# Will this change to a Trainium2 kernel pass its check?

The kernel runs 3 model parts in a row (qwen306, citri, f5) on the 8 cores of one Trainium2 chip. It is written with Tile and Bass and kept as a source tree under src/, which a build step joins into one file. The check builds it, runs it in the instruction-level simulator with the race detector on, and compares the outputs with a reference. The source before the change passes.

## The change

~~~diff
--- a/src/citri/gate.py
+++ b/src/citri/gate.py
@@ -18,8 +18,9 @@
     n = COLS[b]
     with Section(k, f"citri_gate{b}") as s:
         y = [biased(k, s, b, half) for half in range(2)]
-        s.sp.need(y[0])
-        k.stream.pump(s, fill)
+        if fill:
+            s.sp.need(y[0])
+            k.stream.pump(s, fill)
         half = s.dve(nc.vector.tensor_scalar(out=t["lsh"][:, b, :], in0=c.span(f"ls{b}"), scalar1=0.5, scalar2=None, op0=ALU.mult))
         if b == 0:
             y = [blank_outside(k, s, y[i], 3 * i) for i in range(2)]
--- a/src/citri/mix.py
+++ b/src/citri/mix.py
@@ -11,8 +11,7 @@
     for i in range(10 * part, 10 * part + 10):
         m = s.dve(k.nc.vector.tensor_scalar(out=k.t[f"dg{b}"][:, i, :], in0=k.consts.ident[:], scalar1=k.consts.col(f"taps{b}", i), scalar2=None, op0=ALU.mult))
     s.ends_at(m, k.t[f"dg{b}"], k.consts.cols[1], k.consts.ident)
-def mix(k, b, x):
-    block(k, b)
+def sums(k, x):
     x.all_gather((k.t["parts"][:], k.t["part"][:], "R p f -> S p R f"))
 def y_of(k, b, i, n):
     at = (COLS[b] + 1) * (i // 3)
--- a/src/citri/output.py
+++ b/src/citri/output.py
@@ -3,13 +3,16 @@
 from src.citri.config import CT
 from src.common.mm import turn_blocks
 from src.common.order import Section
+from src.qwen306.config import PIECES
 ACT = mybir.ActivationFunctionType
 def own_rows(k):
-    nc, t, c, ar, y0 = k.nc, k.t, k.consts, k.arena, k.q["y0all"]
+    nc, t, c, ar = k.nc, k.t, k.consts, k.arena
     with Section(k, "own_rows") as s:
         turned = s.pe(turn_blocks(s, ar.bank16(6), [t["y1T"][:, i, :] for i in range(CT)]))
-        m = s.act(nc.scalar.copy(y0[:, 0], k.q["y0n"][:]))
-        s.ends_at(m, y0, k.q["y0n"])
+        for i, (c0, c1) in enumerate(PIECES):
+            m = s.act(nc.scalar.copy(k.q[f"y0all{i}"][:, 0], k.q["y0n"][:, c0:c1]))
+            s.ends_at(m, k.q[f"y0all{i}"])
+        s.ends_at(m, k.q["y0n"])
         s.act.need(turned)
         m = s.act(nc.scalar.copy(t["y1all"][0:88, 0], ar.bank16(6)[0:88, 0:768]))
         nc.scalar.preload_act_table(ACT.Exp)
--- a/src/citri/plan.py
+++ b/src/citri/plan.py
@@ -30,7 +30,7 @@
     "diag": (21440, [P, 92], F32),
     "y1T": (21824, [P, 6, 88], BF16),
 }
-IN_RING = {"y1all": (54528, [P, 8, 768], BF16)}
+IN_RING = {"y1all": (33024, [P, 8, 768], BF16)}
 ELSEWHERE = {"cup12": WORK + 36864, "cdown10": WORK + 43008}
 def loads(ins):
     def cut(k):
--- a/src/common/exchange.py
+++ b/src/common/exchange.py
@@ -38,11 +38,13 @@
     def to_zero(self, *moves, sem=0):
         for arm, rank, route in self.arms():
             if not rank:
-                self.cc.wait_entry_barrier(synchronizes=[out[:, 1:] for out, _ in moves])
-            for got, (out, src) in zip(self.cc.sems[sem:], moves):
+                self.cc.wait_entry_barrier(synchronizes=[out[:, 1:] for move in moves for out, _ in move])
+            for got, move in zip(self.cc.sems[sem:], moves):
                 if rank:
-                    self.cc.remote_dma(out[:, rank], src, remote_sem=got, **route(0))
+                    for out, src in move:
+                        self.cc.remote_dma(out[:, rank], src, remote_sem=got, **route(0))
                 else:
                     peers = [logical_to_physical_core_id(arm.logical + r, arm.node_id_4) for r in range(1, 8)]
-                    self.cc.wait_inc(got, sum(route(0, frm=p)["dma_engine_mask"].bit_count() for p in peers), acquire=[out[:, 1:]])
+                    inc = sum(route(0, frm=p)["dma_engine_mask"].bit_count() for p in peers)
+                    self.cc.wait_inc(got, inc * len(move), acquire=[out[:, 1:] for out, _ in move])
 
--- a/src/qwen306/config.py
+++ b/src/qwen306/config.py
@@ -8,4 +8,5 @@
 SCALE = 0.088388348
 A_TILES, B_TILES = (3, 4, 5, 6), (7, 0, 1, 2)
 WARM = 6
+PIECES = (0, 384), (384, 768), (768, 1024)
 
--- a/src/qwen306/output.py
+++ b/src/qwen306/output.py
@@ -1,8 +1,13 @@
 from src.common import kit
+from src.qwen306.config import B_TILES, PIECES
+def rows(k, lo, hi):
+    return [(k.q[f"y0all{i}"][lo:hi], k.q["y0n"][lo:hi, c0:c1]) for i, (c0, c1) in enumerate(PIECES)]
 def store(k):
-    nc, y, out = k.nc, k.q["y0all"], k.outs[0]
+    nc, out = k.nc, k.outs[0]
     with k.tc.If(k.rank(kit.SP) == 0):
-        nc.sync.dma_start(out=out[384:896, :].rearrange("(r t) d -> t r d", t=64), in_=y[0:64])
-        for j, tile in enumerate((7, 0, 1, 2)):
-            nc.sync.dma_start(out=out[128 * tile : 128 * tile + 128, :].rearrange("(r t) d -> t r d", t=16), in_=y[64 + 16 * j : 80 + 16 * j])
+        for i, (c0, c1) in enumerate(PIECES):
+            y = k.q[f"y0all{i}"]
+            nc.sync.dma_start(out=out[384:896, c0:c1].rearrange("(r t) d -> t r d", t=64), in_=y[0:64])
+            for j, tile in enumerate(B_TILES):
+                nc.sync.dma_start(out=out[128 * tile : 128 * tile + 128, c0:c1].rearrange("(r t) d -> t r d", t=16), in_=y[64 + 16 * j : 80 + 16 * j])
 
--- a/src/qwen306/plan.py
+++ b/src/qwen306/plan.py
@@ -1,5 +1,5 @@
 from src.common.arena import BF16, F32, P
-from src.qwen306.config import GROUPS
+from src.qwen306.config import GROUPS, PIECES
 QKV = (("q", 0, 256), ("k", 256, 128), ("v", 384, 128))
 TABLE = {
     **{f"xin{i}": (2048 * i, [P, 1024], BF16) for i in range(8)},
@@ -40,7 +40,7 @@
     "y0T": (31232, [P, 8, 128], BF16),
     "y0n": (33280, [P, 1024], BF16),
 }
-IN_RING = {"y0all": (33024, [P, 8, 1024], BF16)}
+IN_RING = {f"y0all{i}": (at, [P, 8, c1 - c0], BF16) for i, (at, (c0, c1)) in enumerate(zip((54784, 60928, 122368), PIECES))}
 def loads(ins):
     def cut(k):
         return lambda t: t[:].rearrange("p (k n) -> p k n", k=k)
--- a/src/schedule.py
+++ b/src/schedule.py
@@ -2,7 +2,7 @@
 from src.citri import halo
 from src.citri import plan as cplan
 from src.citri.gate import gate
-from src.citri.mix import mix
+from src.citri.mix import block, sums
 from src.common.arena import KEEP
 from src.common.exchange import exchange
 from src.common.kit import ACT, DVE, SP
@@ -53,33 +53,36 @@
 def citri(k):
     t, f = k.t, k.f
     with exchange(k, t["parts"][:]) as x:
-        mix(k, 0, x)
-    gate(k, 0, "fup2", lambda s: setup.condition(k, s))
+        block(k, 0)
+        sums(k, x)
+    gate(k, 0, "fup3", lambda s: setup.condition(k, s))
     mod = (f["mod"][:].rearrange("p (r f) -> p r f", r=8), f["modS"][:], "R p f -> S p R f")
     entry = [(f[f"hA{i}"][:].rearrange("p r k t -> p r (k t)"), f[f"hS{i}"][:].rearrange("p k t -> p (k t)"), "R p f -> S p R f") for i in range(2)]
     entry.append((f["rsA"][:], f["rsS"][:], "R p f -> S p R f"))
-    with exchange(k, t["parts"][:], *(out for out, _, _ in (mod, *entry)), sems=5) as x:
+    y0 = [qwen_output.rows(k, lo, lo + 64) for lo in (0, 64)]
+    with exchange(k, t["parts"][:], *(out for out, _, _ in (mod, *entry)), *(out[:, 1:] for half in y0 for out, _ in half), sems=7) as x:
         x.all_gather(mod, sem=1)
-        mix(k, 1, x)
-        gate(k, 1, "fdown0", lambda s: setup.prepare(k, s), lambda s, i, ready: setup.mean(k, s, i, ready))
+        block(k, 1)
+        x.to_zero(y0[0], sem=5)
+        sums(k, x)
+        x.to_zero(y0[1], sem=6)
+        gate(k, 1, None, lambda s: setup.prepare(k, s), lambda s, i, ready: setup.mean(k, s, i, ready))
         f5_attention.centre(k)
         x.gather_each(*entry[:2], sem=2)
         f5_attention.norm(k)
         x.gather_each(entry[2], sem=4, wait=True)
         citri_output.own_rows(k)
 def f5(k):
-    f = k.f
-    y1, y0a, y0b = ((y, y[:, 0]) for y in (k.t["y1all"][0:88], k.q["y0all"][0:64], k.q["y0all"][64:128]))
-    with exchange(k, f["mA"][:], y1[0][:, 1:], y0a[0][:, 1:], sems=3) as x:
-        x.to_zero(y1, y0a, sem=1)
+    f, y1 = k.f, k.t["y1all"][0:88]
+    with exchange(k, f["mA"][:], y1[:, 1:], sems=2) as x:
+        x.to_zero([(y1, y1[:, 0])], sem=1)
         f5_attention.attention(k)
         x.all_to_all([(f["mA"][:], f["mS"][:])], "R p S t -> S p R t")
     parts = [(f[f"y2all{i}"][:], f[f"y2all{i}"][:, 0]) for i in range(PARTS)]
-    with exchange(k, y0b[0][:, 1:], *(out[:, 1:] for out, _ in parts), stream="out", sems=1 + PARTS) as x:
-        x.to_zero(y0b)
+    with exchange(k, *(out[:, 1:] for out, _ in parts), stream="out", sems=PARTS) as x:
         f5_mlp.mlp(k)
         citri_output.store(k)
         qwen_output.store(k)
-        x.to_zero(*parts, sem=1)
+        x.to_zero(*([part] for part in parts))
     f5_output.store(k)
 
~~~

## Review

No result is in yet; the change moves y0 gathers into the second citri exchange and relocates y1all and y0all. What order of sections and exchanges does src/schedule.py hold before the change?

~~~text
$ cat -n src/schedule.py | sed -n '1,80p'
1	from src.citri import output as citri_output
2	from src.citri import halo
3	from src.citri import plan as cplan
4	from src.citri.gate import gate
5	from src.citri.mix import mix
6	from src.common.arena import KEEP
7	from src.common.exchange import exchange
8	from src.common.kit import ACT, DVE, SP
9	from src.f5 import attention as f5_attention
10	from src.f5 import mlp as f5_mlp
11	from src.f5 import output as f5_output
12	from src.f5 import plan as fplan
13	from src.f5 import setup
14	from src.f5.config import PARTS
15	from src.qwen306 import mlp as qmlp
16	from src.qwen306 import output as qwen_output
17	from src.qwen306 import plan as qplan
18	from src.qwen306.attention import Woven
19	from src.qwen306.oproj import own_x
20	from src.qwen306.start import start, vectors
21	def plans(k):
22	    plan = k.arena.plan
23	    k.q = plan(qplan.TABLE, "q") | plan(qplan.IN_RING, "q", 0)
24	    k.t = plan(cplan.TABLE, "c") | plan(cplan.IN_RING, "c", 0)
25	    k.f = plan(fplan.TABLE, "f") | plan(fplan.KEPT, "f", KEEP)
26	    k.stream.plan(qplan.loads(k.ins))
27	    k.stream.plan(cplan.loads(k.ins), cplan.ELSEWHERE)
28	    k.stream.plan(fplan.loads(k.ins))
29	def run(k):
30	    plans(k)
31	    qwen(k)
32	    citri(k)
33	    f5(k)
34	def qwen(k):
35	    q = k.q
36	    start(k)
37	    own_x(k)
38	    k.stream.fill("down2")
39	    vectors(k)
40	    k.stream.fill("cup00")
41	    woven = Woven(k)
42	    for half, stage in (("B", woven.first), ("A", woven.rest)):
43	        with exchange(k, q[f"mixR{half}"][:]) as x:
44	            stage()
45	            x.all_to_all([tuple(q[f"mix{side}{half}"][:].rearrange("p r h t -> p r (h t)") for side in "RS")], "R p S f -> S p R f")
46	    for engines in ((DVE,), (SP, ACT)):
47	        k.rank(*engines)
48	    qmlp.own_pass(k)
49	    with exchange(k, q["partR0"][:], q["partR1"][:], k.t["eA"][:], sems=3) as x:
50	        qmlp.partner_pass(k, x)
51	        qmlp.finish(k, "fwo0")
52	        halo.gather(k, x, 2)
53	def citri(k):
54	    t, f = k.t, k.f
55	    with exchange(k, t["parts"][:]) as x:
56	        mix(k, 0, x)
57	    gate(k, 0, "fup2", lambda s: setup.condition(k, s))
58	    mod = (f["mod"][:].rearrange("p (r f) -> p r f", r=8), f["modS"][:], "R p f -> S p R f")
59	    entry = [(f[f"hA{i}"][:].rearrange("p r k t -> p r (k t)"), f[f"hS{i}"][:].rearrange("p k t -> p (k t)"), "R p f -> S p R f") for i in range(2)]
60	    entry.append((f["rsA"][:], f["rsS"][:], "R p f -> S p R f"))
61	    with exchange(k, t["parts"][:], *(out for out, _, _ in (mod, *entry)), sems=5) as x:
62	        x.all_gather(mod, sem=1)
63	        mix(k, 1, x)
64	        gate(k, 1, "fdown0", lambda s: setup.prepare(k, s), lambda s, i, ready: setup.mean(k, s, i, ready))
65	        f5_attention.centre(k)
66	        x.gather_each(*entry[:2], sem=2)
67	        f5_attention.norm(k)
68	        x.gather_each(entry[2], sem=4, wait=True)
69	        citri_output.own_rows(k)
70	def f5(k):
71	    f = k.f
72	    y1, y0a, y0b = ((y, y[:, 0]) for y in (k.t["y1all"][0:88], k.q["y0all"][0:64], k.q["y0all"][64:128]))
73	    with exchange(k, f["mA"][:], y1[0][:, 1:], y0a[0][:, 1:], sems=3) as x:
74	        x.to_zero(y1, y0a, sem=1)
75	        f5_attention.attention(k)
76	        x.all_to_all([(f["mA"][:], f["mS"][:])], "R p S t -> S p R t")
77	    parts = [(f[f"y2all{i}"][:], f[f"y2all{i}"][:, 0]) for i in range(PARTS)]
78	    with exchange(k, y0b[0][:, 1:], *(out[:, 1:] for out, _ in parts), stream="out", sems=1 + PARTS) as x:
79	        x.to_zero(y0b)
80	        f5_mlp.mlp(k)
~~~

The file shows the order: the exchange with sems=5 at line 61 holds gate 1, centre, norm and own_rows, and y0all goes out only in f5. How does src/common/exchange.py acquire and wait?

~~~text
$ cat -n src/common/exchange.py | sed -n '1,80p'
1	from contextlib import contextmanager
2	from concourse import mybir
3	from concourse.replica_groups import CoreAddress, get_dma_mask_from_physical, logical_to_physical_core_id
4	ALL = [list(range(8))]
5	@contextmanager
6	def exchange(k, *outs, stream=None, sems=1):
7	    with k.tc.collective(replica_groups=ALL, shared_outs=list(outs), sems=sems, stream=stream, alternate_barrier_sems=True) as cc:
8	        yield Group(k, cc)
9	class Group:
10	    def __init__(self, k, cc):
11	        self.k, self.cc = k, cc
12	    def all_to_all(self, pairs, pattern, sem=0):
13	        inc = sum(self.cc.remote_dma_broadcast_einops(out, src, remote_sem=self.cc.sems[sem], rearrange=pattern) for out, src in pairs)
14	        self.cc.wait_inc(self.cc.sems[sem], inc, acquire=[out for out, _ in pairs])
15	    def all_gather(self, *moves, sem=0):
16	        inc = sum(self.cc.remote_dma_broadcast_einops(out, src, remote_sem=self.cc.sems[sem], repeat=pattern) for out, src, pattern in moves)
17	        self.cc.wait_inc(self.cc.sems[sem], inc, acquire=[out for out, _, _ in moves])
18	    def gather_each(self, *moves, sem=0, wait=False):
19	        for got, (out, src, pattern) in zip(self.cc.sems[sem:], moves):
20	            inc = self.cc.remote_dma_broadcast_einops(out, src, remote_sem=got, repeat=pattern)
21	            self.cc.wait_inc(got, inc, acquire=[out], block_collective=wait and out is moves[-1][0])
22	    def arms(self):
23	        for arm in self.k.tc.SwitchCoreId([mybir.EngineType.Pool]):
24	            rank, me = arm.logical % 8, arm.pa.phys
25	            def route(to, frm=me, arm=arm, rank=rank):
26	                phys = logical_to_physical_core_id(arm.logical - rank + to, arm.node_id_4)
27	                at = CoreAddress.from_physical(phys)
28	                return dict(pid=at.pnc, routing_id=at.rid, dma_engine_mask=get_dma_mask_from_physical(frm, phys))
29	            yield arm, rank, route
30	    def to_partner(self, *moves):
31	        for _, rank, route in self.arms():
32	            way = route(rank ^ 1)
33	            for sem, (out, src) in zip(self.cc.sems, moves):
34	                self.cc.remote_dma(out, src, remote_sem=sem, **way)
35	            got = way["dma_engine_mask"].bit_count()
36	        for sem, (out, _) in zip(self.cc.sems, moves):
37	            self.cc.wait_inc(sem, got, acquire=[out])
38	    def to_zero(self, *moves, sem=0):
39	        for arm, rank, route in self.arms():
40	            if not rank:
41	                self.cc.wait_entry_barrier(synchronizes=[out[:, 1:] for out, _ in moves])
42	            for got, (out, src) in zip(self.cc.sems[sem:], moves):
43	                if rank:
44	                    self.cc.remote_dma(out[:, rank], src, remote_sem=got, **route(0))
45	                else:
46	                    peers = [logical_to_physical_core_id(arm.logical + r, arm.node_id_4) for r in range(1, 8)]
47	                    self.cc.wait_inc(got, sum(route(0, frm=p)["dma_engine_mask"].bit_count() for p in peers), acquire=[out[:, 1:]])
~~~

The exchange code shows that to_zero calls wait_entry_barrier in the rank-0 arm alone; memory placement is still open. How does src/common/arena.py turn the offsets of the plans into addresses?

~~~text
$ cat -n src/common/arena.py | sed -n '1,29p'
1	from concourse import mybir
2	BF16, F32 = mybir.dt.bfloat16, mybir.dt.float32
3	P = 128
4	RING = 126 * 1024
5	KEEP = RING
6	WORK = KEEP + 8192
7	TOTAL = 207 * 1024
8	class Arena:
9	    def __init__(self, nc, stack):
10	        self.nc = nc
11	        self.base = (nc.sbuf_base + 31) // 32 * 32
12	        stack.enter_context(nc.sbuf_tensor("arena", [P, TOTAL], mybir.dt.uint8))
13	        self.placed = {}
14	        self.warm = self.at("warm", [P, 512], BF16, KEEP + 4480)
15	        self.psum = [nc.alloc_psum_tensor(f"pair{i}", [P, 1024], F32) for i in range(4)]
16	    def at(self, name, shape, dtype, offset):
17	        size = 4 if dtype == F32 else 2
18	        for n in shape[1:]:
19	            size *= n
20	        assert offset + size <= TOTAL, (name, offset, size)
21	        t = self.nc.alloc_sbuf_tensor_at(name, list(shape), dtype, offset=self.base + offset)
22	        self.placed[name] = t
23	        return t
24	    def plan(self, table, prefix, base=WORK):
25	        return {n: self.at(f"{prefix}_{n}", shape, dtype, base + off) for n, (off, shape, dtype) in table.items()}
26	    def bank(self, i):
27	        return self.psum[i // 2][:, (i % 2) * 512 : (i % 2 + 1) * 512]
28	    def bank16(self, i):
29	        return self.bank(i).bitcast(BF16)
~~~

Which tiles of src/qwen306/plan.py lie at 54784 to 67072 and at 122368 upward?

~~~text
$ cat -n src/qwen306/plan.py | sed -n '1,57p'
1	from src.common.arena import BF16, F32, P
2	from src.qwen306.config import GROUPS
3	QKV = (("q", 0, 256), ("k", 256, 128), ("v", 384, 128))
4	TABLE = {
5	    **{f"xin{i}": (2048 * i, [P, 1024], BF16) for i in range(8)},
6	    "xT": (66048, [P, 4, 8, 128], BF16),
7	    "ropeA": (20480, [P, 8, 2, 128], BF16),
8	    "ropeB": (24576, [P, 8, 2, 128], BF16),
9	    "cos": (32768, [P, 8, 64], BF16),
10	    "sin": (33792, [P, 8, 64], BF16),
11	    "gain": (35840, [P, 256], BF16),
12	    "ga16": (36352, [P, 8], BF16),
13	    "ga": (36384, [P, 8], F32),
14	    "qk": (36864, [P, 2, 384], BF16),
15	    "t1": (38400, [P, 2, 384], BF16),
16	    "t2": (39936, [P, 2, 384], BF16),
17	    "rop": (41472, [P, 2, 384], BF16),
18	    "junkx0": (43008, [P, 1024], BF16),
19	    "junkx1": (16384, [P, 1024], BF16),
20	    "junk": (28672, [P, 2, 384], BF16),
21	    "stat": (45056, [P, 128], F32),
22	    "qkT": (45568, [P, 3, 1024], BF16),
23	    "V": (51712, [P, 8, 128], BF16),
24	    **{f"prob{i}": (4096 * i, [P, 2, 1024], BF16) for i in range(2)},
25	    "probT": (8192, [P, 2, 2048], BF16),
26	    **{f"mix{side}{half}": (at, [P, 8, 2, 64], BF16)
27	       for side, half, at in (("S", "A", 53760), ("S", "B", 55808), ("R", "A", 57856), ("R", "B", 59904))},
28	    "xo": (61952, [P, 1024], BF16),
29	    "xoT": (64000, [P, 8, 128], BF16),
30	    "x2T": (0, [P, 8, 128], F32),
31	    "sqT": (16384, [P, 8, 128], BF16),
32	    "h2T": (18432, [P, 8, 128], BF16),
33	    "hidO": (20480, [P, 12, 128], BF16),
34	    "hidP": (23552, [P, 12, 128], BF16),
35	    "h2P": (8576, [P, 8, 128], BF16),
36	    "h2S": (14720, [P, 8, 128], BF16),
37	    **{f"part{side}{i}": (at + 3072 * i, [P, (6, 2)[i], 128], F32) for side, at in (("S", 10624), ("R", 70144)) for i in range(2)},
38	    "sil": (26624, [P, 2, 512], F32),
39	    "rb": (30720, [P, 128], F32),
40	    "y0T": (31232, [P, 8, 128], BF16),
41	    "y0n": (33280, [P, 1024], BF16),
42	}
43	IN_RING = {"y0all": (33024, [P, 8, 1024], BF16)}
44	def loads(ins):
45	    def cut(k):
46	        return lambda t: t[:].rearrange("p (k n) -> p k n", k=k)
47	    def rows(w):
48	        return w.rearrange("(k p) n -> p k n", p=P)
49	    out = [(f"w{w}", 8 * n, [(cut(8), ins[f"qwen306_w_{w}"].rearrange("(p k) n -> p k n", k=8))]) for w, _, n in QKV]
50	    for j in range(4):
51	        out.append((f"wo{j}", 4096, [(cut(4), rows(ins["qwen306_w_o"][512 * j : 512 * (j + 1), :]))]))
52	    for j in range(GROUPS):
53	        for w in ("gate", "up"):
54	            out.append((f"{w}{j}", 4096, [(cut(8), rows(ins[f"qwen306_w_{w}"][:, 512 * j : 512 * (j + 1)]))]))
55	    for j in range(GROUPS):
56	        out.append((f"down{j}", 4096, [(cut(4), rows(ins["qwen306_w_down"][512 * j : 512 * (j + 1), :]))]))
57	    return out
~~~

Which tiles of src/citri/plan.py lie in the moved ranges?

~~~text
$ cat -n src/citri/plan.py | sed -n '1,50p'
1	from src.citri.config import EDGE
2	from src.common.arena import BF16, F32, P, WORK
3	TABLE = {
4	    "dg0": (53760, [P, 30, 128], BF16),
5	    "dg1": (61440, [P, 30, 128], BF16),
6	    "xc0": (4096, [P, 6, 96], BF16),
7	    **{f"xc1{i}": (5248 + 192 * i, [P, 96], BF16) for i in range(6)},
8	    "eS": (6400, [P, 2, EDGE], BF16),
9	    "eA": (49152, [P, 12, 2, EDGE], BF16),
10	    "pre0": (8576, [P, 4, 92], F32),
11	    "cen": (10784, [P, 6, 92], F32),
12	    "sq": (35328, [P, 6, 128], BF16),
13	    "pre1": (14112, [P, 4, 92], F32),
14	    "bias": (15616, [P, 12], F32),
15	    "mean": (15680, [P, 92], F32),
16	    "rstd": (10048, [P, 92], F32),
17	    "h": (70080, [P, 6, 94], BF16),
18	    "hid": (71264, [P, 12, 94], BF16),
19	    "yb": (16384, [P, 6, 92], F32),
20	    "x1": (18592, [P, 6, 92], F32),
21	    "sums": (20800, [P, 3, 12], F32),
22	    "part": (20992, [P, 6], F32),
23	    "parts": (21024, [P, 8, 6], F32),
24	    "pool": (21216, [P, 6], F32),
25	    "pool16": (21248, [P, 6], BF16),
26	    "z16": (21280, [P, 1], BF16),
27	    "gate": (21312, [P, 6], F32),
28	    "lsh": (21344, [P, 2, 6], F32),
29	    "rs": (21408, [P, 1], F32),
30	    "diag": (21440, [P, 92], F32),
31	    "y1T": (21824, [P, 6, 88], BF16),
32	}
33	IN_RING = {"y1all": (54528, [P, 8, 768], BF16)}
34	ELSEWHERE = {"cup12": WORK + 36864, "cdown10": WORK + 43008}
35	def loads(ins):
36	    def cut(k):
37	        return lambda t: t[:, 0:3072].rearrange("p (k n) -> p k n", k=k)
38	    def rows(w):
39	        return w.rearrange("(k p) n -> p k n", p=P)
40	    out = []
41	    for b in (0, 1):
42	        for j in range(3):
43	            out.append((f"cup{b}{j}", 3072, [(cut(6), rows(ins[f"citri_w_up{b}"][:, 512 * j : 512 * (j + 1)]))]))
44	        for j in range(3):
45	            out.append((f"cdown{b}{j}", 3072, [(cut(4), rows(ins[f"citri_w_down{b}"][512 * j : 512 * (j + 1), :]))]))
46	        out.append((f"cse{b}", 1344, [
47	            (lambda t: t[:, 0:576].rearrange("p (k n) -> p k n", k=6), rows(ins[f"citri_w_sq{b}"])),
48	            (lambda t: t[0:96, 576:1344], ins[f"citri_w_ex{b}"][:, :]),
49	        ]))
50	    return out
~~~

The f plan shares the same memory. Which tiles of src/f5/plan.py lie in the moved ranges?

~~~text
$ cat -n src/f5/plan.py | sed -n '1,59p'
1	from src.common.arena import BF16, F32, P
2	from src.f5.config import PARTS, WIDE
3	KEPT = {
4	    "turn": (5504, [P, P], BF16),
5	    "cosT": (6144, [P, 512], BF16),
6	    "sinT": (7168, [P, 512], BF16),
7	}
8	TABLE = {
9	    "cnat": (74240, [P, 2, 4, 32], BF16),
10	    "c32": (66048, [32, 2, 512], BF16),
11	    "spread": (68096, [32, P], BF16),
12	    "th": (58880, [P, 8], F32),
13	    "sc16": (58912, [P, 8], BF16),
14	    "modS": (58944, [P, 6], F32),
15	    "mod": (58976, [P, 48], F32),
16	    "mod1": (59168, [P, 16], F32),
17	    "mb": (59232, [P, 16], F32),
18	    "bias": (59296, [P, 3], F32),
19	    "rs": (59328, [P, 1], F32),
20	    "sh16": (59360, [P, 8], BF16),
21	    "wt": (59392, [P, 384], F32),
22	    "xb": (0, [P, 8, 64], F32),
23	    "cen": (2048, [P, 8, 64], F32),
24	    "nrm": (4096, [P, 8, 64], F32),
25	    "sq": (6144, [P, 8, 64], BF16),
26	    **{f"hS{i}": (7168 + 384 * i, [P, 3, 64], BF16) for i in range(2)},
27	    "rsS": (7936, [P, 64], F32),
28	    "rsA": (2048, [P, 8, 64], F32),
29	    **{f"hA{i}": (22880 + 3072 * i, [P, 8, 3, 64], BF16) for i in range(2)},
30	    "qn": (36864, [P, 3, 512], F32),
31	    "qb": (16384, [P, 3, 512], BF16),
32	    "t1": (59392, [P, 2, 512], BF16),
33	    "t2": (61440, [P, 2, 512], BF16),
34	    "qkT": (63488, [P, 2, 512], BF16),
35	    "V": (65536, [P, 4, 128], BF16),
36	    "dg": (70912, [P, 64], F32),
37	    **{f"prob{i}": (20480 + 2048 * i, [P, 2, 512], BF16) for i in range(2)},
38	    "probT": (24576, [P, 2, 1024], BF16),
39	    "stat": (28672, [P, 32], F32),
40	    "mS": (28800, [P, 8, 64], BF16),
41	    "mA": (29824, [P, 8, 64], BF16),
42	    "x2": (30848, [P, 8, 64], F32),
43	    "h2": (66816, [P, 8, 64], BF16),
44	    "hid": (67840, [P, 16, 64], BF16),
45	    "y2T": (69888, [P, 8, 64], BF16),
46	    "x16": (71168, [P, 8, 64], BF16),
47	    **{f"y2all{i}": (36864 + 4096 * i, [64, 8, WIDE], BF16) for i in range(PARTS)},
48	}
49	def loads(ins):
50	    def cut(k, a=0, b=None):
51	        return lambda t: t[:].rearrange("p (k n) -> p k n", k=k)[:, :, a:b]
52	    def rows(w):
53	        return w.rearrange("(k p) n -> p k n", p=P)
54	    out = [(f"fmod{j}", 3072, [(cut(4), rows(ins["f5_w_mod"][512 * j : 512 * (j + 1), :]))]) for j in range(2)]
55	    out.append(("fqkv", 3072, [(cut(8, 128 * j, 128 * (j + 1)), rows(ins[f"f5_w_{n}"])) for j, n in enumerate("qkv")]))
56	    out += [(f"fwo{j}", 4096, [(cut(4), rows(ins["f5_w_o"][512 * j : 512 * (j + 1), :]))]) for j in range(2)]
57	    out += [(f"fup{j}", 4096, [(cut(8), rows(ins["f5_w_up"][:, 512 * j : 512 * (j + 1)]))]) for j in range(4)]
58	    out += [(f"fdown{j}", 4096, [(cut(4), rows(ins["f5_w_down"][512 * j : 512 * (j + 1), :]))]) for j in range(4)]
59	    return out
~~~

The stream's ring also claims memory. Where does src/common/stream.py place its loads and what does pump or fill need?

~~~text
$ cat -n src/common/stream.py | sed -n '1,48p'
1	from src.common.arena import BF16, P, RING
2	from src.common.order import Section
3	SEMS = 12
4	class Item:
5	    def __init__(self, name, cols, parts):
6	        self.name, self.cols, self.parts = name, cols, parts
7	        self.at = self.t = self.sem = self.mark = self.section = self.freed = None
8	class Stream:
9	    def __init__(self, kit):
10	        self.kit = kit
11	        self.sems = [kit.tc.alloc_semaphore(f"ring{i}") for i in range(SEMS)]
12	        self.items, self.order, self.issued, self.head = {}, [], 0, 0
13	    def plan(self, loads, elsewhere={}):
14	        for name, cols, parts in loads:
15	            self.items[name] = item = Item(name, cols, parts)
16	            item.at, item.sem = elsewhere.get(name), self.sems[len(self.order) % SEMS]
17	            if item.at is None:
18	                item.at = self.head if self.head + 2 * cols <= RING else 0
19	                self.head = item.at + (2 * cols + 31) // 32 * 32
20	            item.t = self.kit.arena.at(f"w_{name}", [P, cols], BF16, item.at)
21	            self.order.append(item)
22	    def overwritten(self, item):
23	        end = item.at + 2 * item.cols
24	        return [o for o in self.order[: self.order.index(item)] if o.at < end and item.at < o.at + 2 * o.cols]
25	    def fill(self, last):
26	        with Section(self.kit, f"stream_{last}") as s:
27	            self.pump(s, last)
28	    def pump(self, s, last, engine=None):
29	        while self.issued < len(self.order):
30	            item = self.order[self.issued]
31	            self.issued += 1
32	            for before in self.overwritten(item):
33	                assert before.freed, f"{item.name} would overwrite {before.name}, still in use"
34	                if before.freed[0] is s:
35	                    s.sp.need(before.freed[1])
36	            for view, src in item.parts:
37	                item.mark = s.dma(item.sem, view(item.t), src, engine)
38	            item.section = s
39	            s.ends_at(item.mark, item.t)
40	            if item.name == last:
41	                return item
42	    def use(self, s, name):
43	        item = self.items[name]
44	        assert item.section is not None, f"{name} is not loaded yet"
45	        return item, (item.mark if item.section is s else None)
46	    def free(self, s, name, mark):
47	        self.items[name].freed = (s, mark)
48	        s.ends_at(mark, self.items[name].t)
~~~

The arena puts ring tiles at base 0 and plan tables at WORK; stream.py lines 13 to 21 place loads one after another, so the group count shifts the addresses of the loads behind it. What is GROUPS?

~~~text
$ grep -rnE '^[A-Z_, ]+ = ' src
src/citri/mix.py:8:ALU, ACT, AX = mybir.AluOpType, mybir.ActivationFunctionType, mybir.AxisListType
src/citri/mix.py:9:BACK = 1024.0 / C
src/citri/config.py:1:C, CT = 768, 6
src/citri/config.py:2:HID, HT = 1536, 12
src/citri/config.py:3:TAPS = 5
src/citri/config.py:4:WIDE = 96
src/citri/config.py:5:COLS = (92, 88)
src/citri/config.py:6:A_AT = (2, 0)
src/citri/config.py:7:B_AT = (74, 72)
src/citri/config.py:8:POSITIONS = 640
src/citri/config.py:9:EPS = 1e-6
src/citri/config.py:10:WARM = {"halo": 7, "gelu": 8, "pool": 8, "gate": (5, 6)}
src/citri/config.py:11:EDGE = 52
src/citri/output.py:6:ACT = mybir.ActivationFunctionType
src/citri/gate.py:9:ALU, ACT, AX = mybir.AluOpType, mybir.ActivationFunctionType, mybir.AxisListType
src/citri/plan.py:3:TABLE = {
src/citri/plan.py:33:IN_RING = {"y1all": (54528, [P, 8, 768], BF16)}
src/citri/plan.py:34:ELSEWHERE = {"cup12": WORK + 36864, "cdown10": WORK + 43008}
src/main.py:4:EIGHT = ("core_a", "core_b", "hbm")
src/qwen306/config.py:1:D, TOK, HEAD, HID = 1024, 1024, 128, 3072 // 2
src/qwen306/config.py:2:TILES = TOK // 128
src/qwen306/config.py:3:KT = D // 128
src/qwen306/config.py:4:OT = 2048 // 128
src/qwen306/config.py:5:HT = HID // 128
src/qwen306/config.py:6:GROUPS = HID // 512
src/qwen306/config.py:7:EPS = 1e-6
src/qwen306/config.py:8:SCALE = 0.088388348
src/qwen306/config.py:9:A_TILES, B_TILES = (3, 4, 5, 6), (7, 0, 1, 2)
src/qwen306/config.py:10:WARM = 6
src/qwen306/mlp.py:10:ALU, ACT = mybir.AluOpType, mybir.ActivationFunctionType
src/qwen306/plan.py:3:QKV = (("q", 0, 256), ("k", 256, 128), ("v", 384, 128))
src/qwen306/plan.py:4:TABLE = {
src/qwen306/plan.py:43:IN_RING = {"y0all": (33024, [P, 8, 1024], BF16)}
src/qwen306/attention.py:5:ORDER = (0, 1, 2, 7, 3, 6, 5, 4)
src/qwen306/attention.py:6:EARLY = 3
src/qwen306/attention.py:7:BESIDE = {9: 2, 10: 2, 11: 2}
src/qwen306/attention.py:8:SPLIT = 2 * 5 + 1
src/qwen306/qkv.py:5:ALU, ACT = mybir.AluOpType, mybir.ActivationFunctionType
src/qwen306/qkv.py:6:STEPS = TILES + 4
src/qwen306/qkv.py:7:TURN_X, TURN_HEADS, PROJECT = (0, 7), 1, (2, 3, 4)
(74 lines in all)
~~~

GROUPS is 3; the stream's head puts fmod0 at 54528, fmod1 at 60672 and fqkv at 66816; new y0all1 ends at 67072, which is 256 bytes into fqkv. What do condition and prepare in src/f5/setup.py read and release?

~~~text
$ cat -n src/f5/setup.py | sed -n '1,80p'
1	from concourse import mybir
2	from src.common.mm import blocks, chain, cols, turn_blocks
3	from src.f5.config import GATE_A, GATE_M, KT, SCALE, SCALE_A, SCALE_M, SHIFT_A
4	ALU, ACT = mybir.AluOpType, mybir.ActivationFunctionType
5	def load(k, s):
6	    for j, n in enumerate(("f5_cos", "f5_sin")):
7	        m = s.dma(k.loads[2], k.f["cnat"][:, j], k.ins[n].rearrange("(i p) f -> p i f", p=128))
8	    s.ends_at(m, k.f["cnat"])
9	def tables(k, s):
10	    nc, f, ar = k.nc, k.f, k.arena
11	    a = s.pool(nc.gpsimd.memset(f["turn"][:], 0.0))
12	    b = s.pool(nc.gpsimd.memset(f["spread"][:], 0.0))
13	    s.pool.need(a, b)
14	    for odd, fill in ((1, 1.0), (0, -1.0)):
15	        half = f["turn"][:].rearrange("p (i e) -> p i e", e=2)[:, :, odd]
16	        turn = s.pool(nc.gpsimd.affine_select(out=half, in_=half, pattern=[[-2, 64]], compare_op=ALU.not_equal, fill=fill, base=odd - 1, channel_multiplier=1))
17	    wide = f["spread"][:].rearrange("p (h i e) -> p h i e", h=2, e=2)
18	    spread = s.pool(nc.gpsimd.affine_select(out=wide, in_=wide, pattern=[[0, 2], [-1, 32], [0, 2]], compare_op=ALU.not_equal, fill=1.0, base=0, channel_multiplier=1))
19	    s.dve.need(s.pe(turn_blocks(s, ar.bank16(7), [f["cnat"][:, j, i, :] for j in range(2) for i in range(4)])))
20	    m = s.dve(nc.vector.tensor_copy(f["c32"][:].rearrange("p j n -> p (j n)"), ar.bank16(7)[0:32, :]))
21	    for j, n in enumerate(("cosT", "sinT")):
22	        yield
23	        s.pe.need(m, spread)
24	        s.dve.need(s.pe(nc.tensor.matmul(ar.bank(7), f["spread"][:], f["c32"][:, j, :], start=True, stop=True)))
25	        m = s.dve(nc.vector.tensor_copy(f[n][:], ar.bank(7)))
26	    s.ends_at(turn, f["turn"])
27	    s.ends_at(m, f["spread"], f["cnat"], f["c32"], f["cosT"], f["sinT"], ar.psum[3])
28	def silu_cond(k, s):
29	    nc, f, cond = k.nc, k.f, k.consts.span("f5_cond")
30	    m = s.act(nc.scalar.activation(f["th"][:], cond, ACT.Tanh, scale=0.5))
31	    s.dve.need(m)
32	    m = s.dve(nc.vector.scalar_tensor_tensor(out=f["th"][:], in0=f["th"][:], scalar=1.0, in1=cond, op0=ALU.add, op1=ALU.mult))
33	    s.dve.need(m)
34	    m = s.dve(nc.vector.tensor_scalar(out=f["sc16"][:], in0=f["th"][:], scalar1=0.5, scalar2=None, op0=ALU.mult))
35	    s.ends_at(m, f["th"], f["sc16"], k.consts.cols[2])
36	    return m
37	def modulate(k, s, bank, ready):
38	    f = k.f
39	    s.pe.need(ready)
40	    w = [k.stream.use(s, f"fmod{j}") for j in range(2)]
41	    s.pe.need(*[loaded for _, loaded in w])
42	    for i in range(6):
43	        m = chain(s, k.arena.bank(bank)[:, i : i + 1], [(cols(blocks(w[kk // 4][0].t, 4)[:, kk % 4, :], i), f["sc16"][:, kk : kk + 1]) for kk in range(KT)])
44	    last = s.pe(m)
45	    for j in range(2):
46	        k.stream.free(s, f"fmod{j}", last)
47	    s.ends_at(last, f["sc16"])
48	    return last
49	def condition(k, s):
50	    done = modulate(k, s, 5, silu_cond(k, s))
51	    def keep():
52	        s.dve.need(done)
53	        m = s.dve(k.nc.vector.tensor_tensor(out=k.f["modS"][:], in0=k.arena.bank(5)[:, 0:6], in1=k.consts.span("f5_b_mod"), op=ALU.add))
54	        s.ends_at(m, k.f["modS"], k.consts.cols[2], k.arena.psum[2])
55	    return keep
56	def derived(k, s):
57	    nc, f, c = k.nc, k.f, k.consts
58	    for j, (scale, gate, bias) in enumerate(((SCALE_A, GATE_A, "f5_b_o"), (SCALE_M, GATE_M, "f5_b_down"))):
59	        nc.vector.tensor_scalar(out=f["mod1"][:, 8 * j : 8 * j + 8], in0=f["mod"][:, 8 * scale : 8 * scale + 8], scalar1=1.0, scalar2=None, op0=ALU.add)
60	        m = s.dve(nc.vector.tensor_tensor(out=f["mb"][:, 8 * j : 8 * j + 8], in0=f["mod"][:, 8 * gate : 8 * gate + 8], in1=c.span(bias), op=ALU.mult))
61	    s.ends_at(m, f["mod"], f["mod1"], f["mb"], c.cols[2])
62	    return m
63	def prepare(k, s):
64	    nc, f, c = k.nc, k.f, k.consts
65	    item, loaded = k.stream.use(s, "fqkv")
66	    w, acc = blocks(item.t, KT), k.arena.bank(3)
67	    sh = s.dve(nc.vector.tensor_copy(f["sh16"][:], f["mod"][:, 8 * SHIFT_A : 8 * SHIFT_A + 8]))
68	    s.pe.need(loaded, sh)
69	    for j in range(3):
70	        m = chain(s, acc[:, j : j + 1], [(cols(w[:, kk, :], j), f["sh16"][:, kk : kk + 1]) for kk in range(KT)])
71	    shifted = s.pe(m)
72	    s.dve.need(derived(k, s), shifted)
73	    for j, (n, scale) in enumerate((("q", 1.0), ("k", SCALE), ("v", 1.0))):
74	        m = s.dve(nc.vector.tensor_scalar(out=f["bias"][:, j : j + 1], in0=acc[:, j : j + 1], scalar1=c.col(f"f5_b_{n}"), scalar2=scale, op0=ALU.add, op1=ALU.mult))
75	    s.ends_at(m, f["bias"], k.arena.psum[1], c.cols[2])
76	    s.ends_at(shifted, f["sh16"], item.t)
77	def scale_weights(k, s):
78	    nc, f, m = k.nc, k.f, None
79	    item = k.stream.use(s, "fqkv")[0]
80	    w, gain = blocks(item.t, KT), lambda i: f["mod1"][:, i : i + 1]
~~~

fqkv is read by prepare (setup.py 65 to 76). What do centre, norm and attention in src/f5/attention.py read?

~~~text
$ cat -n src/f5/attention.py | sed -n '1,80p'
1	from concourse import mybir
2	from src.common.attend import Attention
3	from src.common.mm import blocks, chain, cols, turn_blocks
4	from src.common.norm import spread_rstd
5	from src.common.order import Section
6	from src.common.warm import warm
7	from src.f5.setup import scale_weights
8	from src.f5.config import EPS, KT, QT, SCALE, WARM, source
9	ALU, ACT = mybir.AluOpType, mybir.ActivationFunctionType
10	def centre(k):
11	    nc, f, ar = k.nc, k.f, k.arena
12	    with Section(k, "f5_centre") as s:
13	        for i in range(2):
14	            three = slice(3 * i, 3 * i + 3)
15	            m = s.dve(nc.vector.scalar_tensor_tensor(out=f[f"hS{i}"][:], in0=ar.bank(2)[:, 0:64].unsqueeze(1).to_broadcast([128, 3, 64]), scalar=-1.0, in1=k.t["y1T"][:, three, 0:64], op0=ALU.mult, op1=ALU.add))
16	            s.ends_at(m, f[f"hS{i}"])
17	        s.ends_at(m, ar.psum[1], k.t["y1T"])
18	def norm(k):
19	    nc, f, ar = k.nc, k.f, k.arena
20	    with Section(k, "f5_norm") as s:
21	        sq = [s.act(nc.scalar.activation(f["sq"][:, 3 * i : 3 * i + 3, :], f[f"hS{i}"][:], ACT.Square)) for i in range(2)]
22	        wide, m = spread_rstd(k, s, [f["sq"][:, i % 6, :] for i in range(KT)], [sq[i % 6 // 3] for i in range(KT)], 64, 1.0, EPS, 7, f["rs"], f["dg"])
23	        s.act.need(m)
24	        m = s.act(nc.scalar.copy(f["rsS"][:], wide))
25	        s.ends_at(m, f["rsS"], f["sq"], ar.psum[3], f["hS0"], f["hS1"])
26	        marks = [s.dve(nc.vector.tensor_scalar(out=f["xb"][:, i, :], in0=k.t["y1T"][:, source(i), 0:64], scalar1=f["mb"][:, i : i + 1], scalar2=None, op0=ALU.add)) for i in range(KT)]
27	        s.ends_at(marks[-1], f["xb"], f["mb"], k.t["y1T"])
28	        scale_weights(k, s)
29	def qkv(k, s):
30	    nc, f, c, ar = k.nc, k.f, k.consts, k.arena
31	    item, loaded = k.stream.use(s, "fqkv")
32	    warm(k, s, WARM["gather"], 7)
33	    s.pe.need(loaded)
34	    rstd = f["rsA"][:].rearrange("p r t -> p (r t)")
35	    biased, out = [], []
36	    def project(j, half):
37	        pairs = [(cols(blocks(item.t, KT)[:, 3 * half + kk, :], j), f[f"hA{half}"][:, :, kk, :]) for kk in range(3)]
38	        return chain(s, ar.bank(j), pairs, first=half == 0, more=half == 0)
39	    def bias(j, m, scale):
40	        s.dve.need(m)
41	        n = s.dve(nc.vector.tensor_tensor(out=f["qn"][:, j, :], in0=ar.bank(j), in1=rstd, op=ALU.mult))
42	        s.act.need(n)
43	        biased.append(s.act(nc.scalar.activation(f["qb"][:, j, :], f["qn"][:, j, :], ACT.Identity, bias=f["bias"][:, j : j + 1], scale=scale)))
44	        return n
45	    def rope(j):
46	        s.pe.need(biased[j])
47	        m = s.pe(nc.tensor.matmul(ar.bank(3 + j), f["turn"][:], f["qb"][:, j, :], start=True, stop=True))
48	        s.dve.need(biased[j])
49	        a = s.dve(nc.vector.tensor_tensor(out=f["t1"][:, j, :], in0=f["qb"][:, j, :], in1=f["cosT"][:], op=ALU.mult))
50	        s.dve.need(m)
51	        b = s.dve(nc.vector.tensor_tensor(out=f["t2"][:, j, :], in0=ar.bank(3 + j), in1=f["sinT"][:], op=ALU.mult))
52	        s.dve.need(a, b)
53	        out.append(s.dve(nc.vector.tensor_tensor(out=f["qkT"][:, j, :], in0=f["t1"][:, j, :], in1=f["t2"][:, j, :], op=ALU.add)))
54	    first = [project(j, 0) for j in range(3)][-1]
55	    s.ends_at(s.pe(first), f["hA0"])
56	    ready = [s.pe(project(j, 1)) for j in range(2)]
57	    s.sp.need(ready[0])
58	    k.stream.pump(s, "fdown3")
59	    ready.append(s.pe(project(2, 1)))
60	    k.stream.free(s, "fqkv", ready[2])
61	    s.ends_at(ready[2], f["hA1"])
62	    for j, scale in enumerate((1.0, SCALE, 1.0)):
63	        n = bias(j, ready[j], scale)
64	        if j:
65	            rope(j - 1)
66	    s.ends_at(n, f["rsA"])
67	    s.pe.need(biased[2])
68	    turned = s.pe(turn_blocks(s, ar.bank16(5), [cols(f["qb"][:, 2, :], i) for i in range(QT)]))
69	    s.act.need(turned)
70	    v = s.act(nc.scalar.copy(f["V"][:].rearrange("p i n -> p (i n)"), ar.bank16(5)[:, 0:512]))
71	    s.ends_at(v, f["qb"])
72	    s.ends_at(out[1], f["t1"], f["t2"], f["turn"], f["cosT"], f["sinT"])
73	    s.ends_at(biased[2], f["bias"], f["qn"])
74	    return out[1], v
75	def attention(k):
76	    nc, f = k.nc, k.f
77	    with Section(k, "f5_attention") as s:
78	        ready = qkv(k, s)
79	        def scores(u, acc):
80	            i, h = u // 2, 64 * (u % 2)
~~~

fqkv is loaded by the pump and read by prepare (setup.py 65 to 76), scale_weights and qkv (attention.py 31 to 60); qkv frees it only after the y0 sends. What do the pages say of a tensor placed over another live one and read afterwards?

~~~text
$ grep -rnE 'overlap|alloc_sbuf_tensor_at|another tensor|overwritten|clobber|stale' docs
(library or docs, not printed)
~~~

The Tile page, docs/trainium-docs/programming-models/02-tile.md line 154, says of tensors that alloc_sbuf_tensor_at places on shared bytes under different names: for critical sections with done=, outside the body and at its edges, Tile orders their accesses as it orders overlapping ones to a single tensor. fmod1 and fqkv both share bytes with y0all1. Which library file reports a read of stale or foreign bytes?

~~~text
$ grep -rnE '(read|reads) .*(uninitiali|unwritten|stale|another tensor|other tensor|different tensor|overwritten|clobber|garbage)|BadRead|UninitializedRead|check_uninit|poison' lib/concourse
(library or docs, not printed)
~~~

lib/concourse/bass_interp_rust.pyi lines 453 to 465 say the check of reads is on by default and also raises on bytes of another tensor. The f5 lines read show fqkv used after the y0 sends are announced.

## Verdict

1. The change splits y0all into three ring tiles, moves y1all to 33024 and sends y0 inside the second citri exchange, not in f5.
2. Placement: stream.py lines 13 to 21 with the load sizes put cse1 at 51840 to 54528, fmod0 at 54528, fmod1 at 60672 and fqkv at 66816 to 72960. New y0all1 starts at 60928 and takes 8 x 384 x 2 = 6144 bytes, up to 67072. It covers the first 256 bytes of fqkv: row 7, columns 256 to 383. Old y1all ended at 66816 and old y0all at 49408, so neither touched fqkv.
3. fwo0's pump in finish (schedule.py 51) loads fqkv before citri. prepare (setup.py 65 to 70) reads it in gate 1, after both to_zero calls; qkv (attention.py 31 to 60) frees it only in f5. No reload follows.
4. Order: by line 154 of the Tile page, accesses to fqkv and y0all1 are ordered at the edges of a section, so the read likely waits for the arrivals. It then finds rank 7's y0 bytes on rank 0 where q weights stood. The simulator's stub says that by default a read of bytes last written through another tensor raises.
5. fmod0 and fmod1 are freed in gate 0 (setup.py 46). fup3 ends at 122112, below 122368. fdown3 ends at 32768, below 33024. Each wait count is multiplied by the number of pieces in its move: three for y0, one for y1 and for each y2 part.
6. Open: seven semaphore slots and the order of sends on Pool; both likely hold. The foreign read in prepare weighs most.

Forecast: bad read.

## The check

~~~text
tile_stack_qwen306_citri_f5.py: 34 modules, 1760 lines
E   concourse.bass_interp.WorkerFailure: Worker process crashed during simulation: 1 (exit code 1)
E   Worker 1 raised RuntimeError: Attempt to read data for sbuf tensor timed_kernel/w_fqkv_278 (id: 189) accessed memory that's potentially conflicting with
E     - timed_kernel/q_y0all1_162 (debug: Some(OpDebugInfo(OpDebugInfoData { op_name: None, tensorizer_id: None, filename: Some("tile_stack_qwen306_citri_f5.py"), lineno: Some(24), bass_funcname: Some("common_arena__Arena.at"), kernel_name: Some("test_tile_stack_qwen306_citri_f5:timed_kernel"), 
E    [len(self.mem_ids) = 199]
E   caused by RuntimeError: in instruction I-7910: OpDebugInfo(OpDebugInfoData { op_name: None, tensorizer_id: None, filename: Some("tile_stack_qwen306_citri_f5.py"), lineno: Some(278), bass_funcname: Some("common_mm__chain"), kernel_name: Some("test_tile_stack_qwen306_citri_f5:timed_kernel"), 
1 failed
~~~

## Finding the cause

In the output worker 1, that is core 0, read w_fqkv in a chain matmul and met q_y0all1. The arithmetic of ring and pieces points to 256 bytes. Which line now holds the addresses, and do other lines of src place tiles at literal ring offsets?

~~~text
$ grep -rnE '54784|60928|122368|IN_RING|arena\.at\(' src
src/citri/plan.py:33:IN_RING = {"y1all": (33024, [P, 8, 768], BF16)}
src/schedule.py:23:    k.q = plan(qplan.TABLE, "q") | plan(qplan.IN_RING, "q", 0)
src/schedule.py:24:    k.t = plan(cplan.TABLE, "c") | plan(cplan.IN_RING, "c", 0)
src/qwen306/plan.py:43:IN_RING = {f"y0all{i}": (at, [P, 8, c1 - c0], BF16) for i, (at, (c0, c1)) in enumerate(zip((54784, 60928, 122368), PIECES))}
src/common/stream.py:20:            item.t = self.kit.arena.at(f"w_{name}", [P, cols], BF16, item.at)
~~~

The grep shows the addresses at src/qwen306/plan.py line 43 and their ring tiles placed at base 0 by src/schedule.py line 23; line 24, listed earlier, does the same for citri. The free gap is 54528, the end of cse1, to 66816, the start of fqkv: 12288 bytes, the size of two 6144-byte pieces. Does the kernel pass with both pieces placed in that gap?

The message names w_fqkv, read in a chain matmul, in conflict with q_y0all1. The new line 43 of src/qwen306/plan.py puts y0all1 at 60928; its 8 x 384 x 2 = 6144 bytes end at 67072. The stream places fqkv at 66816, so 256 bytes are shared: row 7, columns 256 to 383, over the first q weight block. fqkv is loaded by the pump in finish, then the y0 rows of rank 7 land on core 0 during the second citri exchange, and prepare reads the block (src/f5/setup.py line 70). fmod0 and fmod1 fill 54528 to 66816 and are freed in gate 0, so y0all0 at 54528 and y0all1 at 60672 fit exactly, beyond cse1's end at 54528.

~~~diff
--- a/src/qwen306/plan.py
+++ b/src/qwen306/plan.py
@@ -40,7 +40,7 @@
     "y0T": (31232, [P, 8, 128], BF16),
     "y0n": (33280, [P, 1024], BF16),
 }
-IN_RING = {f"y0all{i}": (at, [P, 8, c1 - c0], BF16) for i, (at, (c0, c1)) in enumerate(zip((54784, 60928, 122368), PIECES))}
+IN_RING = {f"y0all{i}": (at, [P, 8, c1 - c0], BF16) for i, (at, (c0, c1)) in enumerate(zip((54528, 60672, 122368), PIECES))}
 def loads(ins):
     def cut(k):
         return lambda t: t[:].rearrange("p (k n) -> p k n", k=k)
~~~

The kernel likely passes: y0all1 then ends at 66816, where fqkv begins, and y0all0 begins where cse1 ends. The order of sends and the seven semaphore slots were not followed to their last line, so a failure there stays possible.

~~~text
tile_stack_qwen306_citri_f5.py: 34 modules, 1760 lines
Relative error of output 0 in the simulator: 3.079e-03
Relative error of output 1 in the simulator: 3.588e-03
Relative error of output 2 in the simulator: 4.451e-03
1 passed
~~~

## Why

In src/qwen306/plan.py the change placed y0all1 at 60928. Its 6144 bytes per partition end at 67072, while the stream places fqkv at 66816, so 256 bytes are shared. The y0 sends stand in the second citri exchange, ahead of gate 1, whose prepare reads fqkv. The failing run named w_fqkv, read in a chain matmul, in conflict with q_y0all1; the message does not say whether prepare or the later qkv read. With y0all0 at 54528 and y0all1 at 60672, ending at 66816, the check passed. Before the change and in the version that passed, the y0 and y1 tiles gathered on core 0 shared no byte with fqkv; the version whose y0all1 reached into fqkv, sent before fqkv's last read, failed.

Read before the verdict: src/schedule.py:1-80, src/common/exchange.py:1-80, src/common/arena.py:1-29, src/qwen306/plan.py:1-57, src/citri/plan.py:1-50, src/f5/plan.py:1-59, src/common/stream.py:1-48, src/f5/setup.py:1-80, src/f5/attention.py:1-80.
